# Will this change to a Trainium2 kernel pass its check?

The kernel runs 3 model parts in a row (w2v, aftf, olmo1) on the 8 cores of one Trainium2 chip. It is written with Tile and Bass and kept as a source tree under src/, which a build step joins into one file. The check builds it, runs it in the instruction-level simulator with the race detector on, and compares the outputs with a reference. The source before the change passes.

## The change

~~~diff
--- a/src/aftf/own.py
+++ b/src/aftf/own.py
@@ -12,8 +12,8 @@
     def __init__(self, env, space, x, w_o, mix):
         self.env, self.space, self.w_o, self.own = env, space, w_o, mix
         wide = [P, KT, OWN]
-        self.res, self.z = space.tile(wide, F32, "aftf_res"), space.tile(wide, F32, "aftf_z")
-        self.zb, self.h = space.tile(wide, BF16, "aftf_zb"), space.tile(wide, BF16, "aftf_h2")
+        self.res, self.zb = space.tile(wide, F32, "aftf_res"), space.tile(wide, BF16, "aftf_zb")
+        self.z, self.h = space.tile(wide, F32, "aftf_z"), space.tile(wide, BF16, "aftf_h2")
         env.nc.gpsimd.tensor_tensor(self.res[:], x, env.cols["aftf_b_o"].unsqueeze(2).broadcast_to(wide), ALU.add)
         cols = env.cols
         self.norm = FeatureNorm(env, space, 4, self.z[:], self.zb, EPS, "aftf_fn2", cols["aftf_g_m"])
@@ -26,7 +26,7 @@
         for block in self.w_o:
             block.done()
         return first
-    def second_norm(self):
+    def second_norm(self, fill):
         cols, wide = self.env.cols, [P, KT, OWN]
         load = tables.switch(self.env, tables.LOGEXP)
         self.norm.mean()
--- a/src/aftf/plan.py
+++ b/src/aftf/plan.py
@@ -13,47 +13,53 @@
         env = self.env
         env.cols.load(env, env.hold, 7, "rest", VECTORS + more_vectors, env.nc.sync)
         self.near = Near(env, side)
-    def enter(self, x, space, land):
+    def enter(self, x, space, land, w2v):
         env, self.x, self.space = self.env, x, space
         load = tables.switch(env, tables.LOGEXP)
         norm = own.first_norm(env, space, x)
         h = space.tile([P, KT, OWN], BF16, "aftf_h")
         self.mixed = space.tile([P, TOKENS], BF16, "aftf_mix")
         norm.mean()
-        norm.variance(load, then=tables.GELU)
+        w2v.turn_next()
+        norm.variance(load)
+        w2v.root()
+        tables.switch(env, tables.GELU)
         own.gather_norm(env, norm, h, land)
+        w2v.norm_rest()
         self.features = Features(env, space.over(), self.weights, land, self.near.turned)
     def keys(self):
         self.features.keys()
         self.env.stream.more(2, self.features.first)
         return self.features.first
-    def mix(self, land):
+    def mix(self, land, fill):
         f = self.features
         f.values()
         f.turn_keys()
+        fill(1)
         f.denominator()
         f.gates()
         f.turn_values()
+        fill(1)
         f.mix(self.mixed[:])
         self.env.links.scatter([(land[:], self.mixed[:])], "R p (S a) -> S p R a")
     def project(self, land):
         self.own = own.Own(self.env, self.space.over(), self.x, self.weights.w_o, land)
-        self.env.stream.more(2, self.own.project())
-    def second_norm(self, land):
-        self.own.second_norm()
+        self.env.stream.more(3, self.own.project())
+    def second_norm(self, land, fill):
+        self.own.second_norm(fill)
         self.env.links.gather_halves(land, self.own.h)
         self.shared = SharedMlp(self.env, self.own.space.over(), self.weights, land, self.env.cols["aftf_b_mup"])
     def mlp(self, land, fold, rest):
         env, m = self.env, self.shared
         m.biases()
-        fold.step(18)
-        env.stream.more(3, m.up())
-        fold.step(4)
+        fold.step(8)
+        env.stream.more(4, m.up())
+        fold.step(8)
         m.down()
         m.send(land)
         rest()
-        fold.step(20)
+        fold.step(24)
         y = env.hold.tile([P, KT, OWN], BF16, "y1")
-        env.stream.more(1, m.add_up(land, self.own.z, y))
+        env.stream.more(2, m.add_up(land, self.own.z, y))
         return y
 
--- a/src/common/mlp.py
+++ b/src/common/mlp.py
@@ -13,9 +13,9 @@
     return loads
 class Pass:
     LEAD = 2
-    def __init__(self, env, blocks, h, b_up, acc, banks, space, js=range(HID // BLOCK), cols=slice(None), release=True):
+    def __init__(self, env, blocks, h, b_up, acc, banks, space, js=range(HID // BLOCK), cols=slice(None), release=True, opens=True):
         n = cols.stop - cols.start
-        self.env, self.blocks, self.h, self.b_up, self.acc, self.cols, self.release = env, blocks, h, b_up, acc, cols, release
+        self.env, self.blocks, self.h, self.b_up, self.acc, self.cols, self.release, self.opens = env, blocks, h, b_up, acc, cols, release, opens
         self.tiles, self.at = [j * TILES + i for j in js for i in range(TILES)], 0
         name = f"mlp{cols.start}_{self.tiles[0]}"
         self.new_ups = lambda: [env.arena.bank(b, [P, n], F32, f"{name}_up{b}") for b in banks]
@@ -57,7 +57,7 @@
         self.touched += [self.blocks[2 * j + 1].slot, hid, *self.acc.held]
         wait(nc.tensor, self.act, self.gelu_at.get(n))
         for m in range(KT):
-            start = t == 0 and self.acc.opens_bank(m)
+            start = self.opens and t == 0 and self.acc.opens_bank(m)
             w = self.blocks[2 * j + 1].view[:, i, m * P : (m + 1) * P]
             last = nc.tensor.matmul(self.acc[m][:, self.cols], w, hid[:], start=start, stop=t == HID_TILES - 1, skip_group_check=True)
         self.pe.up(last)
--- a/src/common/norm.py
+++ b/src/common/norm.py
@@ -27,46 +27,50 @@
         names, self.taken = self.taken, []
         return {t: (minus[:, i : i + 1], rstd[:, i : i + 1]) for i, t in enumerate(names)}
 class FeatureNorm:
-    def __init__(self, env, space, bank, z, zb, eps, name, gain=None, bias=None):
+    def __init__(self, env, space, bank, z, zb, eps, name, gain=None, bias=None, kept=None):
         self.env, self.z, self.zb, self.eps, self.n, self.gain, self.bias = env, z, zb, eps, z.shape[2], gain, bias
-        wide = [P, KT, self.n]
+        kept, wide = kept or space, [P, KT, self.n]
         parts = 2 if self.n > P else 1
         self.parts = [slice(i * KT // parts, (i + 1) * KT // parts) for i in range(parts)]
-        self.c = space.tile(wide, F32, f"{name}_centred")
-        self.cg = self.c if gain is None else space.tile(wide, F32, f"{name}_gained")
+        self.c = kept.tile(wide, F32, f"{name}_centred")
         self.sq = space.tile(wide, BF16, f"{name}_square")
-        self.rstd = space.tile([P, self.n], F32, f"{name}_rstd")
+        self.rstd = kept.tile([P, self.n], F32, f"{name}_rstd")
         self.stat = lambda what: env.arena.bank(bank, [P, self.n], F32, f"{name}_{what}")
     def _average(self, x, what):
         out = self.stat(what)
         for k in range(KT):
             self.env.nc.tensor.matmul(out[:], self.env.consts.mean[:], x[:, k, :], start=k == 0, stop=k == KT - 1)
         return out
-    def _spread(self, row):
-        return row.unsqueeze(1).broadcast_to([P, KT // len(self.parts), self.n])
+    def _columns(self, column, half):
+        return column[:, half].unsqueeze(2).broadcast_to([P, KT // len(self.parts), self.n])
     def mean(self):
         nc, mean = self.env.nc, self._average(self.zb, "mean")
+        row = mean[:].unsqueeze(1).broadcast_to([P, KT // len(self.parts), self.n])
         for half in self.parts:
-            nc.vector.tensor_tensor(self.c[:, half, :], self.z[:, half, :], self._spread(mean[:]), ALU.subtract)
+            nc.vector.tensor_tensor(self.c[:, half, :], self.z[:, half, :], row, ALU.subtract)
             nc.scalar.activation(self.sq[:, half, :], self.c[:, half, :], ACT.Square)
+    def gained(self):
         for half in self.parts if self.gain is not None else ():
-            g = self.gain[:, half].unsqueeze(2).broadcast_to([P, KT // len(self.parts), self.n])
-            nc.vector.tensor_tensor(self.cg[:, half, :], self.c[:, half, :], g, ALU.mult)
-    def variance(self, load=None, then=None):
-        var = self._average(self.sq, "var")
-        first, last = inverse_std(self.env, self.rstd[:], var[:], self.eps)
+            self.env.nc.vector.tensor_tensor(self.c[:, half, :], self.c[:, half, :], self._columns(self.gain, half), ALU.mult)
+    def spread(self):
+        self.var = self._average(self.sq, "var")
+    def root(self, load=None, then=None):
+        first, last = inverse_std(self.env, self.rstd[:], self.var[:], self.eps)
         if load is not None:
             keep_behind(self.env, first, load)
         return tables.switch(self.env, then, behind=last) if then else None
+    def variance(self, load=None, then=None):
+        self.spread()
+        self.gained()
+        return self.root(load, then)
     def finish(self, out):
-        nc = self.env.nc
+        nc, row = self.env.nc, self.rstd[:].unsqueeze(1).broadcast_to([P, KT // len(self.parts), self.n])
         for half in self.parts:
-            nc.vector.tensor_tensor(out[:, half, :], self.cg[:, half, :], self._spread(self.rstd[:]), ALU.mult)
-        for k in range(KT if self.bias is not None else 0):
-            if k < KT // 2:
-                nc.scalar.activation(out[:, k, :], out[:, k, :], ACT.Identity, bias=self.bias[:, k : k + 1])
-            else:
-                nc.vector.tensor_scalar(out[:, k, :], out[:, k, :], self.bias[:, k : k + 1], None, ALU.add)
+            product = out if self.bias is None else self.c
+            last = nc.vector.tensor_tensor(product[:, half, :], self.c[:, half, :], row, ALU.mult)
+        for half in self.parts if self.bias is not None else ():
+            last = nc.vector.tensor_tensor(out[:, half, :], self.c[:, half, :], self._columns(self.bias, half), ALU.add)
+        return last
 def bias_through(env, bank, weights, shift, own, out, name):
     tiles = out.shape[1]
     ps = env.arena.bank(bank, [P, tiles], F32, f"{name}_ps")
--- a/src/common/project.py
+++ b/src/common/project.py
@@ -13,9 +13,9 @@
             m = slice(i * self.per, min((i + 1) * self.per, KT))
             if m.start < KT:
                 fn(bank[:, : m.stop - m.start, :], m)
-def project(env, acc, weights, act):
+def project(env, acc, weights, act, ms=range(KT)):
     first = None
-    for m in range(KT):
+    for m in ms:
         for k in range(KT):
             mm = env.nc.tensor.matmul(acc[m], weights(k)[:, m * P : (m + 1) * P], act(k), start=k == 0, stop=k == KT - 1)
             first = first or mm
--- a/src/olmo1/glu.py
+++ b/src/olmo1/glu.py
@@ -27,12 +27,12 @@
                 self._silu(i)
                 self._mult(i)
         return start
-    def rest(self):
+    def rest(self, tiles):
         env, nc = self.env, self.env.nc
         pe, act, dve = (env.counters[n] for n in ("pe", "act", "dve"))
         silu_at, mult_at = {}, {}
         with section(env, "glu", pe, act, dve) as done:
-            for i in range(2, HID_TILES):
+            for i in tiles:
                 wait(nc.tensor, act, silu_at.get(i - 2))
                 gate = pe.up(self._products(i, 0)[-1])
                 wait(nc.tensor, dve, mult_at.get(i - 2))
@@ -48,7 +48,7 @@
             free(done, pe, [*self.unit, *self.sides[0], *self.sides[1]])
             free(done, act, [*self.sides[0], *self.silus])
             free(done, dve, [*self.sides[1], *self.silus, self.hid])
-        for block in self.blocks:
+        for block in self.blocks[: tiles.stop]:
             block.done()
         return self.hid
 class Down:
--- a/src/olmo1/plan.py
+++ b/src/olmo1/plan.py
@@ -1,7 +1,7 @@
 from src.common.base import BF16, D, P
 from src.common.rows import to_rows
 from src.olmo1 import entry, finish, glu
-from src.olmo1.config import OWN, ROW_TILES, WIDTH
+from src.olmo1.config import HID_TILES, OWN, ROW_TILES, WIDTH
 from src.olmo1.fold import Fold
 from src.olmo1.loads import Weights, loads
 from src.w2v.config import NEXT_BYTES_AT, REST_BYTES
@@ -16,10 +16,8 @@
         entry.norm_gather(self.env, self.space, y1, land)
         self.rows = to_rows(self.env, self.space, 4, y1[:], OWN, "y1", copies=2)
     def hidden(self, land):
-        self.fold.step(10)
         self.products = glu.Hidden(self.env, self.space, self.weights.glu, land)
         first = self.products.first()
-        self.fold.step(12)
         self.env.stream.resume(first)
         return first
     def send_rows(self, lands, behind):
@@ -27,7 +25,9 @@
         parts = lands.y1.rearrange("(r t) d -> r t d", t=OWN)
         return self.env.links.to_first([(lambda r: parts[r], self.rows[:, 0:D])], behind)
     def first_half(self):
-        self.hid = self.products.rest()
+        for i in range(2, HID_TILES, 2):
+            self.fold.step(8)
+            self.hid = self.products.rest(range(i, i + 2))
         self.parts = [self.space.tile([P, WIDTH], BF16, f"part{t}") for t in range(ROW_TILES)]
         self.down = glu.Down(self.env, self.weights.down, self.hid)
         return self.down.first(self.parts[0])
--- a/src/schedule.py
+++ b/src/schedule.py
@@ -33,20 +33,19 @@
             aftf.near.exponentials()
             w2v.project(lands.mix)
             w2v.mlp()
-            aftf.enter(w2v.next_tokens(), w2v.space.over(), lands.h1)
-            w2v.fill(8)
-            w2v.turn_next()
+            aftf.enter(w2v.next_tokens(), w2v.space.over(), lands.h1, w2v)
+            w2v.fill(6)
             aftf.near.turn()
             aftf.features.biases()
             odd_sent = w2v.send_next(y0, aftf.keys())
-            aftf.mix(lands.mix1)
+            aftf.mix(lands.mix1, w2v.fill)
             env.links.arrive(odd_sent, [y0])
             w2v.fill(6)
             aftf.project(lands.mix1)
         with session(env, SecondLands(env, y0), 12) as lands:
             fold = olmo1.start_fold(aftf.own.space)
-            aftf.second_norm(lands.h2)
-            w2v.fill(8)
+            aftf.second_norm(lands.h2, w2v.fill)
+            w2v.fill(11)
             y1 = aftf.mlp(lands.share, fold, w2v.finish)
             olmo1.enter(y1, lands.unit)
             first = olmo1.hidden(lands.unit)
--- a/src/w2v/config.py
+++ b/src/w2v/config.py
@@ -17,6 +17,5 @@
 HEAD_ROWS = 1024
 REST_BYTES = 2 * 2048
 NEXT_BYTES_AT = 34 * 1024
-FULL = 2
 VECTORS = ["w2v_b_o", "w2v_g_m", "w2v_b_m", "w2v_b_up", "w2v_b_down"]
 
--- a/src/w2v/own.py
+++ b/src/w2v/own.py
@@ -1,7 +1,7 @@
 import concourse.bass as bass
-from src.common import tables
 from src.common.base import ALU, BF16, D, F32, KT, P
 from src.common.norm import FeatureNorm
+from src.common.order import wait_for
 from src.common.project import Accumulators, project
 from src.common.rows import from_rows
 from src.w2v.config import EPS, EVEN, HEAD_ROWS, ODD, OWN, TAIL
@@ -22,23 +22,23 @@
     for parity, at in ((0, TAIL), (1, TAIL + EVEN)):
         nc.vector.tensor_tensor(out[:, :, at : at + EVEN], ps[:, :, parity::2], b.unsqueeze(2).broadcast_to([P, KT, EVEN]), ALU.add)
     return out
-def out_project(env, w_o, own, res, z, zb):
-    nc = env.nc
-    acc = Accumulators(env, (0, 1, 2), OWN, "w2v_o_ps")
-    first = project(env, acc, lambda k: w_o[k // 4].view[:, k % 4, :], lambda k: own[:, k, :])
-    def add(ps, m):
-        nc.vector.tensor_tensor(z[:, m, :], ps, res[:, m, :], ALU.add)
-        nc.scalar.copy(zb[:, m, :], z[:, m, :])
-    acc.drain(add)
-    env.stream.resume(first)
-    for block in w_o:
-        block.done()
-def add_bias(env, z):
+class Part:
+    def __init__(self, env, w_o, mix, res, z, cols, banks, stat, space, kept, name):
+        n = cols.stop - cols.start
+        self.env, self.w_o, self.mix, self.z, self.res = env, w_o, mix, z[:, :, cols], res[:, :, cols]
+        self.cols, self.acc = cols, Accumulators(env, banks, n, f"{name}_o_ps")
+        self.zb = space.tile([P, KT, n], BF16, f"{name}_zb")
+        gain, bias = env.cols["w2v_g_m"], env.cols["w2v_b_m"]
+        self.norm = FeatureNorm(env, space, stat, self.z, self.zb, EPS, name, gain, bias, kept)
+    def project(self, ms=range(KT)):
+        return project(self.env, self.acc, lambda k: self.w_o[k // 4].view[:, k % 4, :], lambda k: self.mix[:, k, self.cols], ms)
+    def add(self):
+        nc = self.env.nc
+        self.acc.drain(lambda ps, m: nc.vector.tensor_tensor(self.z[:, m, :], ps, self.res[:, m, :], ALU.add))
+        nc.scalar.copy(self.zb[:], self.z)
+    def finish(self, h):
+        return self.norm.finish(h[:, :, self.cols])
+def add_bias(env, z, behind):
     bias = env.cols["w2v_b_down"]
-    env.nc.gpsimd.tensor_tensor(z[:], z[:], bias.unsqueeze(2).broadcast_to([P, KT, OWN]), ALU.add)
-def norm(env, space, z, zb, out):
-    fn = FeatureNorm(env, space, 3, z[:], zb, EPS, "w2v_fn", env.cols["w2v_g_m"], env.cols["w2v_b_m"])
-    fn.mean()
-    fn.variance(then=tables.GELU)
-    fn.finish(out)
+    wait_for(env, env.nc.gpsimd.tensor_tensor(z[:], z[:], bias.unsqueeze(2).broadcast_to([P, KT, OWN]), ALU.add), behind)
 
--- a/src/w2v/plan.py
+++ b/src/w2v/plan.py
@@ -1,12 +1,12 @@
+from src.common import tables
 from src.common.base import BF16, F32, KT, P
 from src.common.mlp import Pass
 from src.common.project import Accumulators
 from src.aftf.config import W2V_BYTES
 from src.w2v import output, own
 from src.w2v.attend import attend
-from src.w2v.config import FULL, NEXT, NEXT_BYTES_AT, OWN, REST, REST_BYTES, VECTORS
+from src.w2v.config import NEXT, NEXT_BYTES_AT, OWN, REST, REST_BYTES, VECTORS
 from src.w2v.loads import Weights, loads
-BLOCKS = 8
 ACC_BANKS = (5, 6, 7)
 class W2v:
     def __init__(self, env):
@@ -17,32 +17,52 @@
         def small_loads():
             env.cols.load(env, env.hold, 6, "w2v", VECTORS, env.nc.sync)
             more_loads()
-            self.rows = own.load_rows(env, side)
+            self.side = side.sub(4096)
+            self.rows = own.load_rows(env, self.side.over())
         attend(env, small_loads, land)
         env.cols.turn(env, "w2v")
     def project(self, land):
-        env, self.space = self.env, self.env.arena.space("work")
+        env, w_o, self.space = self.env, self.weights.w_o, self.env.arena.space("work")
         self.z = self.space.tile([P, KT, OWN], F32, "w2v_z")
         self.h = self.space.tile([P, KT, OWN], BF16, "w2v_h2")
         self.hids = [self.space.sub(1024) for _ in range(2)]
         scratch = self.space.over()
         assert scratch.at - env.arena.base["work"] == W2V_BYTES
-        zb = scratch.tile([P, KT, OWN], BF16, "w2v_zb")
         res = own.residual(env, scratch, *self.rows)
-        own.out_project(env, self.weights.w_o, land, res, self.z, zb)
-        self.hids.insert(0, scratch.sub(1536))
-        own.norm(env, scratch, self.z, zb, self.h)
+        ahead = own.Part(env, w_o, land, res, self.z, NEXT, (0,), 3, scratch, None, "w2v_next")
+        self.behind = own.Part(env, w_o, land, res, self.z, REST, (1, 2), 4, scratch, self.side.over(), "w2v_rest")
+        first = ahead.project()
+        ahead.add()
+        self.behind.project(range(0, KT // 2))
+        ahead.norm.mean()
+        self.behind.project(range(KT // 2, KT))
+        env.stream.resume(first)
+        for block in w_o:
+            block.done()
+        env.stream.pause()
+        ahead.norm.variance(then=tables.GELU)
+        self.normed = ahead.finish(self.h)
     def mlp(self):
         env, b_up = self.env, (self.env.cols.tiles["w2v"], self.env.cols["w2v_b_up"])
         self.acc = Accumulators(env, ACC_BANKS, OWN, "w2v_acc")
-        def part(js, cols, banks, i, release):
-            return Pass(env, self.weights.mlp, self.h, b_up, self.acc, banks, self.hids[i], js, cols, release)
-        part(range(0, FULL), slice(0, OWN), (0, 1, 2), 0, True).run()
-        own.add_bias(env, self.z)
-        part(range(FULL, BLOCKS), NEXT, (0, 1, 2), 1, False).run()
-        env.stream.pause()
-        self.rest = part(range(FULL, BLOCKS), REST, (0, 1), 2, True)
+        def part(cols, banks, i, ahead):
+            return Pass(env, self.weights.mlp, self.h, b_up, self.acc, banks, self.hids[i], cols=cols, release=not ahead, opens=ahead)
+        ahead, norm = part(NEXT, (0, 3), 0, True), self.behind.norm
+        ahead.step(4)
+        self.behind.add()
+        ahead.step(4)
+        norm.mean()
+        ahead.step(4)
+        norm.spread()
+        norm.gained()
+        own.add_bias(env, self.z, self.normed)
+        ahead.run()
+        self.rest = part(REST, (0, 1), 1, False)
         output.add_up(env, self.acc, self.z, self.y, NEXT)
+    def root(self):
+        self.behind.norm.root()
+    def norm_rest(self):
+        self.behind.finish(self.h)
     def next_tokens(self):
         return self.y[:, :, NEXT]
     def fill(self, count):
~~~

## Review

The first hunk of the diff exchanges the places of aftf_zb and aftf_z in src/aftf/own.py, and FeatureNorm loses its gained tile. What does src/aftf/own.py read or write through these tiles before and after the norm?

~~~text
$ cat -n src/aftf/own.py | sed -n '1,60p'
1	from src.common import tables
2	from src.common.base import ALU, BF16, F32, KT, P
3	from src.common.norm import FeatureNorm
4	from src.common.project import Accumulators, project
5	from src.aftf.config import EPS, OWN
6	def first_norm(env, space, x):
7	    return FeatureNorm(env, space, 3, x, x, EPS, "aftf_fn", env.cols["aftf_g_a"])
8	def gather_norm(env, norm, h, land):
9	    norm.finish(h)
10	    env.links.gather([(land[:].rearrange("p r k t -> p r (k t)"), h[:].rearrange("p k t -> p (k t)"))], "R p f -> S p R f")
11	class Own:
12	    def __init__(self, env, space, x, w_o, mix):
13	        self.env, self.space, self.w_o, self.own = env, space, w_o, mix
14	        wide = [P, KT, OWN]
15	        self.res, self.z = space.tile(wide, F32, "aftf_res"), space.tile(wide, F32, "aftf_z")
16	        self.zb, self.h = space.tile(wide, BF16, "aftf_zb"), space.tile(wide, BF16, "aftf_h2")
17	        env.nc.gpsimd.tensor_tensor(self.res[:], x, env.cols["aftf_b_o"].unsqueeze(2).broadcast_to(wide), ALU.add)
18	        cols = env.cols
19	        self.norm = FeatureNorm(env, space, 4, self.z[:], self.zb, EPS, "aftf_fn2", cols["aftf_g_m"])
20	    def project(self):
21	        nc = self.env.nc
22	        acc = Accumulators(self.env, (3,), OWN, "aftf_o_ps")
23	        first = project(self.env, acc, lambda k: self.w_o[k // 4].view[:, k % 4, :], lambda k: self.own[:, k, :])
24	        acc.drain(lambda ps, m: nc.vector.tensor_tensor(self.z[:, m, :], ps, self.res[:, m, :], ALU.add))
25	        nc.scalar.copy(self.zb[:], self.z[:])
26	        for block in self.w_o:
27	            block.done()
28	        return first
29	    def second_norm(self):
30	        cols, wide = self.env.cols, [P, KT, OWN]
31	        load = tables.switch(self.env, tables.LOGEXP)
32	        self.norm.mean()
33	        self.norm.variance(load, then=tables.GELU)
34	        self.norm.finish(self.h)
35	        self.env.nc.gpsimd.tensor_tensor(self.z[:], self.z[:], cols["aftf_b_mdown"].unsqueeze(2).broadcast_to(wide), ALU.add)
~~~

Own takes res, z, zb and h from the space it is given, and line 34 writes h as the norm's output and line 35 reads and writes z after it; the caller's space is not shown here. The plan hunk gives own.space.over() to SharedMlp and raises stream.more from 1 to 2 around add_up. Where does SharedMlp in src/aftf/mlp.py place its tiles?

~~~text
$ cat -n src/aftf/mlp.py | sed -n '1,70p'
1	from src.common.base import ACT, ALU, BF16, CORES, F32, KT, P
2	from src.common.norm import bias_through
3	from src.common.section import free, section, wait
4	from src.aftf.config import HID_TILES, OWN, TOKENS, W2V_BYTES
5	class SharedMlp:
6	    def __init__(self, env, space, weights, h, b_up):
7	        self.env, self.weights, self.h, self.b_up = env, weights, h, b_up
8	        self.hid = space.tile([P, HID_TILES, TOKENS], BF16, "aftf_hid")
9	        work = env.arena.space("work", skip=W2V_BYTES)
10	        self.parts = [work.tile([P, CORES, KT // 2, OWN], BF16, f"aftf_part{i}") for i in range(2)]
11	        self.ups = [env.arena.bank(i, [P, TOKENS], F32, f"aftf_up_ps{i}") for i in range(HID_TILES)]
12	    def biases(self):
13	        env, up = self.env, self.weights.up.view
14	        shift = env.hold.tile([P, KT], BF16, "aftf_shift_m")
15	        env.nc.vector.tensor_copy(shift[:], env.cols["aftf_b_m"])
16	        self.bias = env.hold.tile([P, HID_TILES], F32, "aftf_up_bias")
17	        bias_through(env, 4, lambda i, k: up[:, k, i * P : (i + 1) * P], shift, self.b_up, self.bias[:], "aftf_up_bias")
18	    def up(self):
19	        nc, up, first = self.env.nc, self.weights.up.view, None
20	        for half in range(2):
21	            for i, ps in enumerate(self.ups):
22	                for k in range(half * KT // 2, (half + 1) * KT // 2):
23	                    act = self.h[half][:, :, k % (KT // 2), :]
24	                    mm = nc.tensor.matmul(ps[:], up[:, k, i * P : (i + 1) * P], act, start=k == 0, stop=k == KT - 1, skip_group_check=True)
25	                    first = first or mm
26	                if half:
27	                    nc.scalar.activation(self.hid[:, i, :], ps[:], ACT.Gelu_apprx_tanh, bias=self.bias[:, i : i + 1])
28	        self.weights.up.done()
29	        return first
30	    def down(self):
31	        env, nc, weights = self.env, self.env.nc, self.weights.down
32	        pe, act = env.counters["pe"], env.counters["act"]
33	        banks = [env.arena.bank(b, [P, TOKENS], F32, f"aftf_down_ps{b}") for b in range(HID_TILES)]
34	        emptied = {}
35	        with section(env, "aftf_down", pe, act) as done:
36	            for m in range(KT):
37	                ps, (half, at) = banks[m % len(banks)], divmod(m, KT // 2)
38	                wait(nc.tensor, act, emptied.get(m - len(banks)))
39	                for i in range(HID_TILES):
40	                    w = weights.view[:, i, m * P : (m + 1) * P]
41	                    last = nc.tensor.matmul(ps[:], w, self.hid[:, i, :], start=i == 0, stop=i == HID_TILES - 1)
42	                wait(nc.scalar, pe, pe.up(last))
43	                copy = nc.scalar.copy(self.parts[half][:, :, at, :], ps[:].rearrange("p (s t) -> p s t", t=OWN))
44	                emptied[m] = act.up(copy)
45	                if at == KT // 2 - 1:
46	                    free(done, act, [self.parts[half]])
47	            free(done, pe, [self.hid, weights.slot, *banks])
48	            free(done, act, banks)
49	        weights.done()
50	    def send(self, lands):
51	        flat = "p s m t -> p s (m t)"
52	        self.env.links.scatter([(land[:], part[:].rearrange(flat)) for land, part in zip(lands, self.parts)], "R p S a -> S p R a")
53	    def add_up(self, lands, z, y):
54	        nc, ps, first = self.env.nc, self.env.arena.bank(4, [P, 2, KT // 2 * OWN], F32, "aftf_sum_ps"), None
55	        for half, land in enumerate(lands):
56	            for r in range(CORES):
57	                mm = nc.tensor.matmul(ps[:, half], self.env.consts.identity[:], land[:, r, :], start=r == 0, stop=r == CORES - 1)
58	                first = first or mm
59	        nc.vector.tensor_tensor(y[:].rearrange("p m t -> p (m t)"), ps[:].rearrange("p h c -> p (h c)"), z[:].rearrange("p m t -> p (m t)"), ALU.add)
60	        return first
~~~

SharedMlp puts both aftf_part tiles in work after W2V_BYTES, so their reach against aftf_z must be worked out. Open hazards: aftf_part over aftf_z; PSUM opening by NEXT alone for REST; side space holding REST centred values; and, from the olmo1 hunk, rest() split into pairs with block.done repeated. What does glu.py clear or reuse at each section boundary?

~~~text
$ cat -n src/olmo1/glu.py | sed -n '1,80p'
1	from src.common.base import ACT, ALU, BANK, BF16, F32, KT, P
2	from src.common.section import free, section, wait
3	from src.olmo1.config import HID_TILES, SENDERS, TOKENS, WIDTH
4	class Hidden:
5	    def __init__(self, env, space, blocks, unit):
6	        self.env, self.blocks, self.unit = env, blocks, unit
7	        self.hid = space.tile([P, HID_TILES, TOKENS], BF16, "olmo_hid")
8	        self.silus = [space.tile([P, TOKENS], F32, f"silu{i}") for i in range(2)]
9	        self.sides = [[env.arena.bank(2 * side + i, [P, TOKENS], F32, f"glu_ps{side}{i}") for i in range(2)] for side in range(2)]
10	    def _products(self, i, side, ks=range(KT)):
11	        w, c = self.blocks[i // 2 * 2 + side].view, slice((i % 2) * P, (i % 2) * P + P)
12	        ps, half = self.sides[side][i % 2], KT // 2
13	        def product(k):
14	            act = self.unit[k // half][:, 0:SENDERS, k % half, :]
15	            return self.env.nc.tensor.matmul(ps[:], w[:, k, c], act, start=k == 0, stop=k == KT - 1, skip_group_check=True)
16	        return [product(k) for k in ks]
17	    def _silu(self, i):
18	        return self.env.nc.scalar.activation(self.silus[i % 2][:], self.sides[0][i % 2][:], ACT.Silu)
19	    def _mult(self, i):
20	        return self.env.nc.vector.tensor_tensor(self.hid[:, i, :], self.silus[i % 2][:], self.sides[1][i % 2][:], ALU.mult)
21	    def first(self):
22	        both = [(i, side) for i in range(2) for side in range(2)]
23	        start = [self._products(i, side, range(KT // 2))[0] for i, side in both][0]
24	        for i, side in both:
25	            self._products(i, side, range(KT // 2, KT))
26	            if side:
27	                self._silu(i)
28	                self._mult(i)
29	        return start
30	    def rest(self):
31	        env, nc = self.env, self.env.nc
32	        pe, act, dve = (env.counters[n] for n in ("pe", "act", "dve"))
33	        silu_at, mult_at = {}, {}
34	        with section(env, "glu", pe, act, dve) as done:
35	            for i in range(2, HID_TILES):
36	                wait(nc.tensor, act, silu_at.get(i - 2))
37	                gate = pe.up(self._products(i, 0)[-1])
38	                wait(nc.tensor, dve, mult_at.get(i - 2))
39	                up = pe.up(self._products(i, 1)[-1])
40	                wait(nc.scalar, dve, mult_at.get(i - 2))
41	                wait(nc.scalar, pe, gate)
42	                silu_at[i] = act.up(self._silu(i))
43	                wait(nc.vector, act, silu_at[i])
44	                wait(nc.vector, pe, up)
45	                mult_at[i] = dve.up(self._mult(i))
46	                if i % 2:
47	                    free(done, pe, [b.slot for b in self.blocks[i - 1 : i + 1]])
48	            free(done, pe, [*self.unit, *self.sides[0], *self.sides[1]])
49	            free(done, act, [*self.sides[0], *self.silus])
50	            free(done, dve, [*self.sides[1], *self.silus, self.hid])
51	        for block in self.blocks:
52	            block.done()
53	        return self.hid
54	class Down:
55	    def __init__(self, env, blocks, hid):
56	        self.env, self.blocks, self.hid = env, blocks, hid
57	    def _products(self, t, c, ps):
58	        rows, cols = slice(t * P, (t + 1) * P), slice(c * BANK, (c + 1) * BANK)
59	        def product(i):
60	            w = self.blocks[i // 2].view[:, i % 2, cols]
61	            return self.env.nc.tensor.matmul(ps[:], self.hid[:, i, rows], w, start=i == 0, stop=i == HID_TILES - 1)
62	        return [product(i) for i in range(HID_TILES)]
63	    def _banks(self, t):
64	        return [self.env.arena.bank(4 * (1 - t) + c, [P, BANK], F32, "down_ps") for c in range(WIDTH // BANK)]
65	    def first(self, part):
66	        nc, starts = self.env.nc, []
67	        for c, ps in enumerate(self._banks(0)):
68	            starts.append(self._products(0, c, ps)[-1])
69	            copy = nc.vector.tensor_copy if c % 2 else nc.scalar.copy
70	            copy(part[:, c * BANK : (c + 1) * BANK], ps[:])
71	        return starts[0]
72	    def second(self, part):
73	        env, nc, banks = self.env, self.env.nc, self._banks(1)
74	        pe, act, dve = (env.counters[n] for n in ("pe", "act", "dve"))
75	        with section(env, "down", pe, act, dve) as done:
76	            for c, ps in enumerate(banks):
77	                engine, copy, counter = (nc.vector, nc.vector.tensor_copy, dve) if c % 2 else (nc.scalar, nc.scalar.copy, act)
78	                wait(engine, pe, pe.up(self._products(1, c, ps)[-1]))
79	                counter.up(copy(part[:, c * BANK : (c + 1) * BANK], ps[:]))
80	            free(done, pe, [self.hid, *banks, *(b.slot for b in self.blocks)])
~~~

glu.py line 51 calls done on the blocks and lines 48 to 50 free the units, sides, silus and hid at each section end, so the split calls repeat both; lines 36, 38 and 40 lose the waits over a section boundary. Where are section, free, done, the stream counts, sub, over, opens_bank, the sizes in the config files and the fold steps defined?

~~~text
$ grep -rnE 'def (done|section|free|wait|sub|over|space|bank|opens_bank|more|resume|pause|wait_for|keep_behind|step|inverse_std|switch|run|start_fold|held)\b|^(OWN|TOKENS|W2V_BYTES|HID_TILES|KT|D|P|NEXT|REST|EVEN|TAIL|KEYS|BLOCK|TILES|BANK|CORES|HID)( =|, )' src
src/olmo1/config.py:2:TOKENS = 256
src/olmo1/config.py:5:HID = 1024
src/olmo1/config.py:6:HID_TILES = HID // P
src/olmo1/config.py:7:OWN = 64
src/olmo1/plan.py:11:    def start_fold(self, space):
src/olmo1/fold.py:8:    def step(self, count):
src/schedule.py:24:def run(tc, ins, outs):
src/common/norm.py:4:def inverse_std(env, out, var, eps):
src/common/section.py:10:def section(env, name, *counters):
src/common/section.py:16:def free(done, counter, tiles, value=None):
src/common/section.py:21:def wait(engine, counter, value):
src/common/base.py:3:P = 128
src/common/base.py:4:CORES = 8
src/common/base.py:5:D = 1024
src/common/base.py:6:KT = D // P
src/common/base.py:15:BANK = 512
src/common/arena.py:23:    def space(self, zone, skip=0, size=None):
src/common/arena.py:27:    def bank(self, number, shape, dtype, name):
src/common/arena.py:51:    def sub(self, size):
src/common/arena.py:56:    def over(self):
src/common/stream.py:13:    def done(self):
src/common/stream.py:49:    def pause(self):
src/common/stream.py:51:    def more(self, count, gate):
src/common/stream.py:55:    def resume(self, gate):
src/common/tables.py:5:def switch(env, name, behind=None):
src/common/mlp.py:4:HID = 4096
src/common/mlp.py:5:BLOCK = 512
src/common/mlp.py:6:TILES = BLOCK // P
src/common/mlp.py:7:HID_TILES = HID // P
src/common/mlp.py:26:    def run(self):
src/common/mlp.py:28:    def step(self, count):
src/common/order.py:5:def wait_for(env, later, earlier):
src/common/order.py:10:def keep_behind(env, later, earlier):
src/common/project.py:9:    def opens_bank(self, m):
src/aftf/config.py:2:TOKENS = 512
src/aftf/config.py:3:TILES = TOKENS // P
src/aftf/config.py:4:OWN = 64
src/aftf/config.py:6:HID_TILES = 4
src/aftf/config.py:7:W2V_BYTES = 9728
src/w2v/config.py:2:TOKENS = 1280
(46 lines in all)
~~~

The aftf sizes are OWN 64, TOKENS 512 and W2V_BYTES 9728; the grep also placed done, pause, more and resume in src/common/stream.py. The diff raises more() from 2 to 3, 3 to 4 and 1 to 2, and repeats done. What does done do when repeated, and what slot and queue order do more, pause and resume set?

~~~text
$ cat -n src/common/stream.py | sed -n '1,75p'
1	from src.common.arena import SLOTS
2	from src.common.base import P
3	from src.common.order import wait_for
4	SLOT = 4096
5	class Block:
6	    def __init__(self, stream, srcs):
7	        self.stream, self.srcs, self.views, self.slot, self.over = stream, srcs, None, None, False
8	        assert all(s.shape[0] == P for s in srcs) and sum(s.shape[1] * s.shape[2] for s in srcs) <= SLOT
9	    @property
10	    def view(self):
11	        (one,) = self.views
12	        return one
13	    def done(self):
14	        self.stream.release(self)
15	def fetch(env, sem, tile, transfers, queue=None, behind=None):
16	    with env.tc.tile_critical(name="fetch", done={(sem, 16 * len(transfers)): [tile]}):
17	        wait_for(env, env.tc.active_crit_inst, behind)
18	        for dst, src in transfers:
19	            (queue or env.nc.sync).dma_start(dst, src).then_inc(sem, 16)
20	class Stream:
21	    def __init__(self, env, slots):
22	        self.env, self.slots, self.blocks, self.loaded, self.freed = env, slots, [], 0, 0
23	        self.sems = [env.tc.alloc_semaphore(f"slot{i}") for i in range(SLOTS)]
24	        self.gate, self.paused, self.lent = None, True, 0
25	    def lend(self):
26	        self.lent += 1
27	        return self.sems[SLOTS - self.lent]
28	    def plan(self, loads):
29	        new = [Block(self, src if isinstance(src, list) else [src]) for src in loads]
30	        self.blocks += new
31	        return new
32	    def fill(self, upto):
33	        while self.loaded < min(upto, len(self.blocks)):
34	            block = self.blocks[self.loaded]
35	            slot, at, block.views = self.slots(), 0, []
36	            block.slot = slot
37	            for src in block.srcs:
38	                _, k, n = src.shape
39	                block.views.append(slot[:, at : at + k * n].rearrange("p (k n) -> p k n", k=k))
40	                at += k * n
41	            fetch(self.env, self.sems[self.loaded % SLOTS], slot, list(zip(block.views, block.srcs)), behind=self.gate)
42	            self.loaded += 1
43	    def release(self, block):
44	        block.over = True
45	        while self.freed < len(self.blocks) and self.blocks[self.freed].over:
46	            self.freed += 1
47	        if not self.paused:
48	            self.fill(self.freed + SLOTS)
49	    def pause(self):
50	        self.paused = True
51	    def more(self, count, gate):
52	        self.gate = gate
53	        assert self.loaded + count <= self.freed + SLOTS
54	        self.fill(self.loaded + count)
55	    def resume(self, gate):
56	        self.paused, self.gate = False, gate
57	        self.fill(self.freed + SLOTS)
58	def row_tiles(w):
59	    return w[:, :].rearrange("(k p) n -> p k n", p=P)
60	def row_runs(w):
61	    return w[:, :].rearrange("(p k) n -> p k n", p=P)
~~~

done sets over, advances freed and, unless the stream is paused, fills up to freed plus SLOTS, so repeating it is harmless, and more() asserts loaded plus count against freed plus SLOTS. NEXT now keeps each block of the MLP without release. The stream imports SLOTS from src/common/arena.py: how many slots are there, and how do sub, over and bank place tiles and reserve bytes?

~~~text
$ cat -n src/common/arena.py | sed -n '1,75p'
1	from math import prod
2	from concourse import mybir
3	from src.common.base import KIB
4	SLOT_BYTES = 8 * KIB
5	SLOTS = 17
6	ZONES = dict(hold=11 * KIB, lands=24 * KIB + 512, work=36 * KIB, ring=SLOTS * SLOT_BYTES)
7	SIDE = 12 * KIB
8	LIMIT = 207 * KIB + 768
9	ALIGN = 32
10	BANK_BYTES = 2 * KIB
11	class Arena:
12	    def __init__(self, stack, tc):
13	        assert sum(ZONES.values()) <= LIMIT, sum(ZONES.values())
14	        self.sbuf = stack.enter_context(tc.sbuf_pool(name="arena", bufs=1))
15	        self.psum = stack.enter_context(tc.psum_pool(name="banks", bufs=1))
16	        self.base, at = {}, 0
17	        for name, size in ZONES.items():
18	            self.base[name] = at
19	            at += size
20	    @staticmethod
21	    def base_of_slot(n):
22	        return n * SLOT_BYTES
23	    def space(self, zone, skip=0, size=None):
24	        end = self.base[zone] + (ZONES[zone] if size is None else skip + size)
25	        assert end <= self.base[zone] + ZONES[zone]
26	        return Space(self, zone, self.base[zone] + skip, end)
27	    def bank(self, number, shape, dtype, name):
28	        assert number * BANK_BYTES + prod(shape[1:]) * mybir.dt.size(dtype) <= 8 * BANK_BYTES
29	        return self.psum.tile(shape, dtype, name=name, offset=number * BANK_BYTES)
30	    def banks(self, numbers, shape, dtype, name):
31	        return Turns(lambda i: self.bank(numbers[i % len(numbers)], shape, dtype, name))
32	class Turns:
33	    def __init__(self, make):
34	        self.make, self.count = make, 0
35	    def __call__(self):
36	        self.count += 1
37	        return self.make(self.count - 1)
38	class Space:
39	    def __init__(self, arena, zone, at, end):
40	        self.arena, self.zone, self.at, self.end = arena, zone, at, end
41	    def _take(self, shape, dtype):
42	        at, size = self.at, prod(shape[1:]) * mybir.dt.size(dtype)
43	        self.at += -(-size // ALIGN) * ALIGN
44	        assert self.at <= self.end, f"{self.zone}: {self.at - self.end} bytes too many"
45	        return at
46	    def tile(self, shape, dtype, name):
47	        return self.arena.sbuf.tile(shape, dtype, name=name, offset=self._take(shape, dtype))
48	    def turns(self, n, shape, dtype, name):
49	        places = [self._take(shape, dtype) for _ in range(n)]
50	        return Turns(lambda i: self.arena.sbuf.tile(shape, dtype, name=name, offset=places[i % n]))
51	    def sub(self, size):
52	        at = self.at
53	        self.at += -(-size // ALIGN) * ALIGN
54	        assert self.at <= self.end
55	        return Space(self.arena, self.zone, at, self.at)
56	    def over(self):
57	        return Space(self.arena, self.zone, self.at, self.end)
~~~

There are 17 slots; w_o free leaves 17 loads, and aftf res ends at 17152 and z begins at 18176, against the part end 9728 + 2 x 4096 = 17920 if aftf starts at 9728. The w2v hunk puts the tiles of load_rows and the kept tiles of the REST norm in side.sub(4096). Where does side lie, what else takes it, and which pause, more and resume frame the loads?

~~~text
$ grep -rnE 'SIDE|\bside\b.*(tile|sub|over|space|Near|rows|loads)|stream\.(more|resume|pause|plan|lend|fill)|Stream\(|\.slots|"ring"|W2V_BYTES|NEXT_BYTES_AT|^(NEXT|REST|TAIL|EVEN|ODD|OWN|BLOCK)\b.*=|HID_TILES =|= .*slice\(' src
src/olmo1/config.py:6:HID_TILES = HID // P
src/olmo1/config.py:7:OWN = 64
src/olmo1/plan.py:7:from src.w2v.config import NEXT_BYTES_AT, REST_BYTES
src/olmo1/plan.py:10:        self.env, self.weights = env, Weights(env.stream.plan(loads(env.ins)))
src/olmo1/plan.py:15:        self.space = self.env.arena.space("work", skip=REST_BYTES, size=NEXT_BYTES_AT - REST_BYTES)
src/olmo1/plan.py:23:        self.env.stream.resume(first)
src/olmo1/glu.py:11:        w, c = self.blocks[i // 2 * 2 + side].view, slice((i % 2) * P, (i % 2) * P + P)
src/olmo1/glu.py:58:        rows, cols = slice(t * P, (t + 1) * P), slice(c * BANK, (c + 1) * BANK)
src/olmo1/loads.py:7:        c = slice(b * PAIR, (b + 1) * PAIR)
src/schedule.py:3:from src.common.arena import SIDE, SLOTS, Arena
src/schedule.py:22:    env.stream = Stream(env, env.arena.space("ring").turns(SLOTS, [P, SLOT], BF16, "slot"))
src/schedule.py:30:            side = env.arena.space("lands", skip=SIDE)
src/schedule.py:31:            w2v.attend(lands.mix, side, lambda: aftf.small_loads(side, olmo1_config.VECTORS))
src/common/norm.py:34:        self.parts = [slice(i * KT // parts, (i + 1) * KT // parts) for i in range(parts)]
src/common/arena.py:7:SIDE = 12 * KIB
src/common/stream.py:22:        self.env, self.slots, self.blocks, self.loaded, self.freed = env, slots, [], 0, 0
src/common/stream.py:35:            slot, at, block.views = self.slots(), 0, []
src/common/mlp.py:5:BLOCK = 512
src/common/mlp.py:7:HID_TILES = HID // P
src/common/project.py:13:            m = slice(i * self.per, min((i + 1) * self.per, KT))
src/aftf/config.py:4:OWN = 64
src/aftf/config.py:6:HID_TILES = 4
src/aftf/config.py:7:W2V_BYTES = 9728
src/aftf/mlp.py:4:from src.aftf.config import HID_TILES, OWN, TOKENS, W2V_BYTES
src/aftf/mlp.py:9:        work = env.arena.space("work", skip=W2V_BYTES)
src/aftf/plan.py:11:        self.env, self.weights = env, Weights(env.stream.plan(loads(env.ins)))
src/aftf/plan.py:28:        self.env.stream.more(2, self.features.first)
src/aftf/plan.py:41:        self.env.stream.more(2, self.own.project())
src/aftf/plan.py:50:        env.stream.more(3, m.up())
src/aftf/plan.py:57:        env.stream.more(1, m.add_up(land, self.own.z, y))
src/aftf/features.py:54:            c = slice(r * P, TOKENS)
src/w2v/config.py:13:TAIL, EVEN, ODD = 32, 64, 64
src/w2v/config.py:14:OWN = TAIL + EVEN + ODD
src/w2v/config.py:15:REST = slice(0, TAIL + EVEN)
src/w2v/config.py:16:NEXT = slice(TAIL + EVEN, OWN)
src/w2v/config.py:19:NEXT_BYTES_AT = 34 * 1024
src/w2v/plan.py:4:from src.aftf.config import W2V_BYTES
src/w2v/plan.py:7:from src.w2v.config import FULL, NEXT, NEXT_BYTES_AT, OWN, REST, REST_BYTES, VECTORS
src/w2v/plan.py:13:        self.env, self.weights = env, Weights(env.stream.plan(loads(env.ins)))
src/w2v/plan.py:15:    def attend(self, land, side, more_loads):
(47 lines in all)
~~~

side is lands from byte 12288, and more() gates the loads counted from 17 at the pause. New hazards: w2v_rest_var on bank 4 lives from spread in mlp until root in enter, with turn_next between; and fill(1) now splits the features' steps while REST owns banks 0, 1 and acc 5 to 7. Who takes each PSUM bank, and does a taker lie in those spans?

~~~text
$ grep -rnE '(arena|self)\.banks?\(|Accumulators\(|_rows\(|bias_through\(|stat\(|cols\.turn|def (turn|values|keys|denominator|gates|mix|biases|turn_\w+|send_next|exponentials)\(' src
src/olmo1/plan.py:17:        self.rows = to_rows(self.env, self.space, 4, y1[:], OWN, "y1", copies=2)
src/olmo1/plan.py:25:    def send_rows(self, lands, behind):
src/olmo1/finish.py:11:    ps = env.arena.bank(4 + t, [P, OUT], F32, "share_ps")
src/olmo1/glu.py:9:        self.sides = [[env.arena.bank(2 * side + i, [P, TOKENS], F32, f"glu_ps{side}{i}") for i in range(2)] for side in range(2)]
src/olmo1/glu.py:64:        return [self.env.arena.bank(4 * (1 - t) + c, [P, BANK], F32, "down_ps") for c in range(WIDTH // BANK)]
src/schedule.py:32:            env.cols.turn(env, "rest")
src/schedule.py:54:            y1_sent = olmo1.send_rows(lands, first)
src/common/norm.py:39:        self.stat = lambda what: env.arena.bank(bank, [P, self.n], F32, f"{name}_{what}")
src/common/norm.py:41:        out = self.stat(what)
src/common/norm.py:70:def bias_through(env, bank, weights, shift, own, out, name):
src/common/norm.py:72:    ps = env.arena.bank(bank, [P, tiles], F32, f"{name}_ps")
src/common/warm.py:5:    ps = env.arena.bank(bank, [P, BANK], F32, "warm_ps")
src/common/arena.py:31:        return Turns(lambda i: self.bank(numbers[i % len(numbers)], shape, dtype, name))
src/common/mlp.py:21:        self.new_ups = lambda: [env.arena.bank(b, [P, n], F32, f"{name}_up{b}") for b in banks]
src/common/project.py:6:        self.held = [env.arena.bank(b, [P, self.per, n], F32, f"{name}{i}") for i, b in enumerate(numbers)]
src/common/rows.py:2:def to_rows(env, space, bank, y, tokens, name, copies=1):
src/common/rows.py:4:    ps = env.arena.bank(bank, [tokens, KT, P], BF16, f"{name}_ps")
src/common/rows.py:11:def from_rows(env, bank, x, tokens, name):
src/common/rows.py:12:    ps = env.arena.bank(bank, [P, KT, tokens], BF16, f"{name}_ps")
src/common/columns.py:19:    def turn(self, env, group):
src/common/columns.py:21:        ps = env.arena.bank(bank, [P, total], BF16, f"turn_{group}")
src/aftf/near.py:13:    def exponentials(self):
src/aftf/near.py:20:    def turn(self):
src/aftf/near.py:22:            ps = self.env.arena.bank(3 + r % 2, [P, TILES, P], BF16, "near_turn")
src/aftf/mlp.py:11:        self.ups = [env.arena.bank(i, [P, TOKENS], F32, f"aftf_up_ps{i}") for i in range(HID_TILES)]
src/aftf/mlp.py:12:    def biases(self):
src/aftf/mlp.py:17:        bias_through(env, 4, lambda i, k: up[:, k, i * P : (i + 1) * P], shift, self.b_up, self.bias[:], "aftf_up_bias")
src/aftf/mlp.py:33:        banks = [env.arena.bank(b, [P, TOKENS], F32, f"aftf_down_ps{b}") for b in range(HID_TILES)]
src/aftf/mlp.py:54:        nc, ps, first = self.env.nc, self.env.arena.bank(4, [P, 2, KT // 2 * OWN], F32, "aftf_sum_ps"), None
src/aftf/plan.py:26:    def keys(self):
src/aftf/plan.py:30:    def mix(self, land):
src/aftf/own.py:22:        acc = Accumulators(self.env, (3,), OWN, "aftf_o_ps")
src/aftf/features.py:12:    def biases(self):
src/aftf/features.py:17:        bias_through(env, 4, lambda j, k: kvq[j][:, k, :], shift, env.cols["aftf_b_k", 3], self.bias[:], "kvq_bias")
src/aftf/features.py:19:        ps = self.env.arena.bank(bank, [P, TOKENS], F32, f"aftf_proj{j}")
src/aftf/features.py:24:    def keys(self):
src/aftf/features.py:31:    def values(self):
src/aftf/features.py:34:    def gates(self):
src/aftf/features.py:41:        ps = self.env.arena.bank(bank, [P, TILES, P], BF16, f"{name}_turn")
src/aftf/features.py:45:    def turn_keys(self):
(78 lines in all)
~~~

The first 40 matches show near_turn on banks 3 and 4, bias and sum on 4; the w2v bank of turn_next was past them, so that is still open. REST centred values and rstd now stay in lands, behind Near's tiles in side, until finish. Which tiles are placed in the lands zone, in side and in the olmo1 and fold spaces, with what sizes?

~~~text
$ grep -rnE '"lands"|class \w*(Lands|Fold)|lands?\w*\.tile|side\.|side\b.*\.tile|space\.(tile|turns)\(|skip=|WIDTH =|SENDERS =|to_rows\(.*[0-9]|from_rows\(.*[0-9]|fold\.step' src
src/olmo1/config.py:4:WIDTH = 2048
src/olmo1/config.py:8:SENDERS = TOKENS // OWN
src/olmo1/plan.py:15:        self.space = self.env.arena.space("work", skip=REST_BYTES, size=NEXT_BYTES_AT - REST_BYTES)
src/olmo1/plan.py:17:        self.rows = to_rows(self.env, self.space, 4, y1[:], OWN, "y1", copies=2)
src/olmo1/plan.py:19:        self.fold.step(10)
src/olmo1/plan.py:22:        self.fold.step(12)
src/olmo1/plan.py:31:        self.parts = [self.space.tile([P, WIDTH], BF16, f"part{t}") for t in range(ROW_TILES)]
src/olmo1/fold.py:3:class Fold:
src/olmo1/fold.py:7:        self.second = space.turns(4, [P, PAIR], BF16, "fold_second")
src/olmo1/finish.py:5:    res = space.tile([P, ROW_TILES, OUT], BF16, "olmo_res")
src/olmo1/glu.py:7:        self.hid = space.tile([P, HID_TILES, TOKENS], BF16, "olmo_hid")
src/olmo1/glu.py:8:        self.silus = [space.tile([P, TOKENS], F32, f"silu{i}") for i in range(2)]
src/olmo1/entry.py:6:    unit = space.tile([P, KT, OWN], BF16, "olmo_unit")
src/schedule.py:30:            side = env.arena.space("lands", skip=SIDE)
src/common/norm.py:11:        self.stats = space.turns(turns, [P, 2, stats], F32, "row_stats")
src/common/norm.py:12:        self.mv = space.turns(turns, [P, most, aggr], F32, "row_mv")
src/common/norm.py:13:        self.minus = space.turns(turns, [P, most], F32, "row_minus")
src/common/norm.py:14:        self.rstd = space.turns(turns, [P, most], F32, "row_rstd")
src/common/norm.py:35:        self.c = space.tile(wide, F32, f"{name}_centred")
src/common/norm.py:36:        self.cg = self.c if gain is None else space.tile(wide, F32, f"{name}_gained")
src/common/norm.py:37:        self.sq = space.tile(wide, BF16, f"{name}_square")
src/common/norm.py:38:        self.rstd = space.tile([P, self.n], F32, f"{name}_rstd")
src/common/arena.py:23:    def space(self, zone, skip=0, size=None):
src/common/mlp.py:22:        self.hids = [space.tile([P, n], BF16, f"{name}_hid{i}") for i in range(self.LEAD + 2)]
src/common/lands.py:3:    return [space.tile([P, CORES, KT // 2, 64], BF16, f"{name}{i}") for i in range(2)]
src/common/lands.py:4:class FirstLands:
src/common/lands.py:6:        space = env.arena.space("lands")
src/common/lands.py:7:        self.mix = space.tile([P, CORES, 160], BF16, "land_mix")
src/common/lands.py:8:        self.h1 = space.tile([P, CORES, KT, 64], BF16, "land_h1")
src/common/lands.py:9:        self.mix1 = space.tile([P, CORES, 64], BF16, "land_mix1")
src/common/lands.py:13:class SecondLands:
src/common/lands.py:15:        nc, space = env.nc, env.arena.space("lands")
src/common/lands.py:17:        self.share = [space.tile([P, CORES, KT // 2 * 64], BF16, f"land_part{i}") for i in range(2)]
src/common/rows.py:2:def to_rows(env, space, bank, y, tokens, name, copies=1):
src/common/rows.py:7:    out = space.tile([tokens, copies * D], BF16, f"{name}_rows")
src/common/consts.py:7:        self.identity = space.tile([P, P], BF16, "identity")
src/common/consts.py:9:        self.mean = space.tile([P, P], BF16, "mean_matrix")
src/common/consts.py:13:            self.eps[e] = space.tile([P, 1], F32, f"eps{e}")
src/common/columns.py:11:        stage = space.tile([total, P], BF16, f"rows_{group}")
src/aftf/near.py:7:        self.pos = space.tile([P, TILES, TOKENS], BF16, "pos")
(79 lines in all)
~~~

mix, h1 and mix1 in FirstLands sum to 2560 + 8192 + 1024 = 11776, below 12288, and mlp.py line 22 makes LEAD + 2 = 4 hid tiles, so NEXT and REST need 512 and 768 bytes of 1024. Each more() turns on how many blocks the REST steps free: when does Pass free and finish a block, and what guards its banks?

~~~text
$ cat -n src/common/mlp.py | sed -n '14,72p'
14	class Pass:
15	    LEAD = 2
16	    def __init__(self, env, blocks, h, b_up, acc, banks, space, js=range(HID // BLOCK), cols=slice(None), release=True):
17	        n = cols.stop - cols.start
18	        self.env, self.blocks, self.h, self.b_up, self.acc, self.cols, self.release = env, blocks, h, b_up, acc, cols, release
19	        self.tiles, self.at = [j * TILES + i for j in js for i in range(TILES)], 0
20	        name = f"mlp{cols.start}_{self.tiles[0]}"
21	        self.new_ups = lambda: [env.arena.bank(b, [P, n], F32, f"{name}_up{b}") for b in banks]
22	        self.hids = [space.tile([P, n], BF16, f"{name}_hid{i}") for i in range(self.LEAD + 2)]
23	        self.pe, self.act = env.counters["pe"], env.counters["act"]
24	    def left(self):
25	        return len(self.tiles) + self.LEAD - self.at
26	    def run(self):
27	        self.step(self.left())
28	    def step(self, count):
29	        steps, over = range(self.at, self.at + min(count, self.left())), []
30	        self.at += len(steps)
31	        self.gelu_at, self.touched, self.gelus = {}, [], []
32	        self.ups = self.new_ups()
33	        with section(self.env, "mlp", self.pe, self.act) as done:
34	            for n in steps:
35	                if n < len(self.tiles):
36	                    self._up(n)
37	                if n >= self.LEAD:
38	                    over += self._down(done, n - self.LEAD)
39	            free(done, self.pe, [t for t in self.touched if not any(t is b.slot for b in over)])
40	            free(done, self.act, self.gelus)
41	        for block in over:
42	            block.done()
43	    def _up(self, n):
44	        nc, t, ps, hid = self.env.nc, self.tiles[n], self.ups[n % len(self.ups)], self.hids[n % len(self.hids)]
45	        (j, i), act = divmod(t, TILES), self.h[:, :, self.cols]
46	        self.touched += [self.blocks[2 * j].slot, self.h, ps]
47	        self.gelus += [ps, hid, self.b_up[0]]
48	        wait(nc.tensor, self.act, self.gelu_at.get(n - len(self.ups)))
49	        for k in range(KT):
50	            w = self.blocks[2 * j].view[:, k, i * P : (i + 1) * P]
51	            last = nc.tensor.matmul(ps[:], w, act[:, k, :], start=k == 0, stop=k == KT - 1)
52	        wait(nc.scalar, self.pe, self.pe.up(last))
53	        self.gelu_at[n] = self.act.up(nc.scalar.activation(hid[:], ps[:], ACT.Gelu_apprx_tanh, bias=self.b_up[1][:, t : t + 1]))
54	    def _down(self, done, n):
55	        nc, t, hid = self.env.nc, self.tiles[n], self.hids[n % len(self.hids)]
56	        j, i = divmod(t, TILES)
57	        self.touched += [self.blocks[2 * j + 1].slot, hid, *self.acc.held]
58	        wait(nc.tensor, self.act, self.gelu_at.get(n))
59	        for m in range(KT):
60	            start = t == 0 and self.acc.opens_bank(m)
61	            w = self.blocks[2 * j + 1].view[:, i, m * P : (m + 1) * P]
62	            last = nc.tensor.matmul(self.acc[m][:, self.cols], w, hid[:], start=start, stop=t == HID_TILES - 1, skip_group_check=True)
63	        self.pe.up(last)
64	        if not (self.release and i == TILES - 1):
65	            return []
66	        pair = self.blocks[2 * j : 2 * j + 2]
67	        free(done, self.pe, [b.slot for b in pair if any(t is b.slot for t in self.touched)])
68	        return pair
~~~

Lines 64 to 68 free a pair after its last down and LEAD is 2, so fill(6) frees 2 blocks and more(2) at 17 loaded passes with 19 against 19. The turn_next bank and the fold's block use remain open. Which bank does turn_next give to_rows, and which slot view does each fold step write?

~~~text
$ grep -rnE 'to_rows\(|def (turn_next|send_next|fill|finish|step|root)\(|self\.second|gpsimd|divmod|PAIR|self\.at\b|next_rows|\.rows =|stop_fold|return self\.rows' src
src/olmo1/config.py:11:PAIR = 2 * P
src/olmo1/plan.py:17:        self.rows = to_rows(self.env, self.space, 4, y1[:], OWN, "y1", copies=2)
src/olmo1/fold.py:2:from src.olmo1.config import PAIR
src/olmo1/fold.py:7:        self.second = space.turns(4, [P, PAIR], BF16, "fold_second")
src/olmo1/fold.py:8:    def step(self, count):
src/olmo1/fold.py:11:            w, part = self.blocks[b].view, self.second()
src/olmo1/loads.py:2:from src.olmo1.config import HID, HID_TILES, PAIR
src/olmo1/loads.py:6:    for b in range(HID // PAIR):
src/olmo1/loads.py:7:        c = slice(b * PAIR, (b + 1) * PAIR)
src/olmo1/loads.py:12:        n = 2 * HID // PAIR
src/common/norm.py:61:    def finish(self, out):
src/common/arena.py:40:        self.arena, self.zone, self.at, self.end = arena, zone, at, end
src/common/arena.py:42:        at, size = self.at, prod(shape[1:]) * mybir.dt.size(dtype)
src/common/arena.py:43:        self.at += -(-size // ALIGN) * ALIGN
src/common/arena.py:44:        assert self.at <= self.end, f"{self.zone}: {self.at - self.end} bytes too many"
src/common/arena.py:52:        at = self.at
src/common/arena.py:53:        self.at += -(-size // ALIGN) * ALIGN
src/common/arena.py:54:        assert self.at <= self.end
src/common/arena.py:55:        return Space(self.arena, self.zone, at, self.at)
src/common/arena.py:57:        return Space(self.arena, self.zone, self.at, self.end)
src/common/stream.py:32:    def fill(self, upto):
src/common/mlp.py:19:        self.tiles, self.at = [j * TILES + i for j in js for i in range(TILES)], 0
src/common/mlp.py:25:        return len(self.tiles) + self.LEAD - self.at
src/common/mlp.py:28:    def step(self, count):
src/common/mlp.py:29:        steps, over = range(self.at, self.at + min(count, self.left())), []
src/common/mlp.py:30:        self.at += len(steps)
src/common/mlp.py:45:        (j, i), act = divmod(t, TILES), self.h[:, :, self.cols]
src/common/mlp.py:56:        j, i = divmod(t, TILES)
src/common/rows.py:2:def to_rows(env, space, bank, y, tokens, name, copies=1):
src/common/exchange.py:39:                    wait_for(env, env.nc.gpsimd.dma_start(dst(0), src), behind)
src/common/exchange.py:54:                wait_for(env, env.nc.gpsimd.dma_start(out, land), behind)
src/aftf/near.py:8:        self.rows = space.tile([P, TILES, TOKENS], BF16, "near_rows")
src/aftf/near.py:19:        nc.gpsimd.affine_select(near[:], near[:], pattern=pattern, compare_op=ALU.is_ge, fill=0.0, base=0, channel_multiplier=1)
src/aftf/mlp.py:37:                ps, (half, at) = banks[m % len(banks)], divmod(m, KT // 2)
src/aftf/own.py:17:        env.nc.gpsimd.tensor_tensor(self.res[:], x, env.cols["aftf_b_o"].unsqueeze(2).broadcast_to(wide), ALU.add)
src/aftf/own.py:35:        self.env.nc.gpsimd.tensor_tensor(self.z[:], self.z[:], cols["aftf_b_mdown"].unsqueeze(2).broadcast_to(wide), ALU.add)
src/aftf/features.py:10:        self.rows = {n: space.tile([P, TILES, P], BF16, f"{n}_rows") for n in ("num", "den")}
src/aftf/features.py:36:        nc.gpsimd.tensor_scalar(half[:], self.bias[:, 2:3], 0.5, None, ALU.mult)
src/aftf/features.py:38:        nc.gpsimd.tensor_scalar(self.gate[:], self.gate[:], 1.0, 0.5, ALU.add, ALU.mult)
src/w2v/mixing.py:13:        self.rows = space.turns(2, [P, HEADS, E], BF16, "mix_rows")
(61 lines in all)
~~~

No turn_next, root or bank of it appeared; fold.py line 11 takes a block's view, but its block order was not shown. By the diff the NEXT steps are in src/w2v/plan.py, and w2v's turn_next and fill are called from src/aftf/plan.py and src/schedule.py. Which bank, if any, does that file give to turn_next while w2v_rest_var lives on bank 4, and what does finish use?

~~~text
$ cat -n src/w2v/plan.py | sed -n '12,70p'
12	    def __init__(self, env):
13	        self.env, self.weights = env, Weights(env.stream.plan(loads(env.ins)))
14	        self.y = env.hold.tile([P, KT, OWN], BF16, "y0")
15	    def attend(self, land, side, more_loads):
16	        env = self.env
17	        def small_loads():
18	            env.cols.load(env, env.hold, 6, "w2v", VECTORS, env.nc.sync)
19	            more_loads()
20	            self.rows = own.load_rows(env, side)
21	        attend(env, small_loads, land)
22	        env.cols.turn(env, "w2v")
23	    def project(self, land):
24	        env, self.space = self.env, self.env.arena.space("work")
25	        self.z = self.space.tile([P, KT, OWN], F32, "w2v_z")
26	        self.h = self.space.tile([P, KT, OWN], BF16, "w2v_h2")
27	        self.hids = [self.space.sub(1024) for _ in range(2)]
28	        scratch = self.space.over()
29	        assert scratch.at - env.arena.base["work"] == W2V_BYTES
30	        zb = scratch.tile([P, KT, OWN], BF16, "w2v_zb")
31	        res = own.residual(env, scratch, *self.rows)
32	        own.out_project(env, self.weights.w_o, land, res, self.z, zb)
33	        self.hids.insert(0, scratch.sub(1536))
34	        own.norm(env, scratch, self.z, zb, self.h)
35	    def mlp(self):
36	        env, b_up = self.env, (self.env.cols.tiles["w2v"], self.env.cols["w2v_b_up"])
37	        self.acc = Accumulators(env, ACC_BANKS, OWN, "w2v_acc")
38	        def part(js, cols, banks, i, release):
39	            return Pass(env, self.weights.mlp, self.h, b_up, self.acc, banks, self.hids[i], js, cols, release)
40	        part(range(0, FULL), slice(0, OWN), (0, 1, 2), 0, True).run()
41	        own.add_bias(env, self.z)
42	        part(range(FULL, BLOCKS), NEXT, (0, 1, 2), 1, False).run()
43	        env.stream.pause()
44	        self.rest = part(range(FULL, BLOCKS), REST, (0, 1), 2, True)
45	        output.add_up(env, self.acc, self.z, self.y, NEXT)
46	    def next_tokens(self):
47	        return self.y[:, :, NEXT]
48	    def fill(self, count):
49	        self.rest.step(count)
50	    def finish(self):
51	        self.rest.run()
52	        output.add_up(self.env, self.acc, self.z, self.y, REST)
53	        self.rest_rows = output.turn_rest(self.env, self.env.arena.space("work", size=REST_BYTES), self.y)
54	    def turn_next(self):
55	        self.next_rows = output.turn_next(self.env, self.env.arena.space("work", skip=NEXT_BYTES_AT), self.y)
56	    def send_next(self, land, behind):
57	        return output.send_next(self.env, self.next_rows, land, behind)
58	    def send_rest(self, land, behind):
59	        return output.send_rest(self.env, self.rest_rows, land, behind)
~~~

plan.py gives turn_next its work bytes at 34 KiB but leaves its bank to output.turn_next, so those lines did not show the bank; finish uses the first 4096 work bytes. More_loads precedes load_rows at lines 19 and 20, so REST bytes follow Near. The bank stays open, as do the features' banks around fill(1). Does the changed kernel pass the check?

## Verdict

1. Dropping the gained tile moves aftf Own down 2048 bytes. If enter starts at 9728, c, sq, rstd, h and mix (2048+1024+256+1024+1024) put res at 15104, zb at 17152, z at 18176. aftf_part ends at 9728+2x4096=17920 (aftf/mlp.py:9-10), so z, read at line 59, stays clear; the old order would have put z at 17152.
2. NEXT frees no MLP block. Likely 16 MLP and 5 aftf blocks: 17 slots give 17 loads at the pause. Pass lines 64-68 with LEAD 2 free 2, 6 and 10 blocks after 6, 14 and 25 steps; more() reaches 19, 22 and 26 against 19, 23 and 27 (stream.py:53). The last reaches 28, likely below 38.
3. REST starts nothing: mlp.py:60 opened by bank before as well, so NEXT likely opens the whole bank; PSUM semantics were not read.
4. Kept REST tiles need 3072+384 of 4096 bytes in side, behind Near; first lands end at 11776, before 12288.
5. Repeated block.done sets over again and, unless the stream is paused, fills up to freed plus SLOTS (stream.py:43-48). Split GLU sections likely get their lost waits from Tile; section.py was not read.
6. Fold steps still total 64; fold order was not read.
7. Open: the turn_next bank against w2v_rest_var on 4, and feature banks around fill(1). Both are weighed as likely safe.

Forecast: passes.

## The check

~~~text
tile_stack_w2v_aftf_olmo1.py: 44 modules, 1566 lines
Relative error of output 0 in the simulator: 3.322e-03
Relative error of output 1 in the simulator: 4.329e-03
Relative error of output 2 in the simulator: 5.381e-03
1 passed
~~~

## What the pass rests on

The check passed, so no open hazard fired. An aftf_part tile is 8 x 4 x 64 x 2 = 4096 bytes, so the end 17920 is 9728 + 2 x 4096. The order of zb and z in own.py keeps z beyond that end. How does Tile treat a tile read after an overlapping tile was allocated?

~~~text
$ grep -rnE 'overlap|tile slot|def release|auto.?release|released|last (use|access|read)' lib/concourse/tile.py
(library or docs, not printed)
~~~

tile.py matched six lines, on views, collectives and pools at 78, 596, 751, 2147, 2149 and 2724, and did not show how an overlap of tiles is handled; the allocator is likely in the Rust stubs. In the files below lib/concourse, where are the tile slot, its release and the offset of a pool tile described?

~~~text
$ grep -rnE 'tile slot|offset: *(int|Optional)|offset=.*tile|overlapping (tile|alloc)|potentially conflicting|release.*(slot|tile)|implicit.*release' lib/concourse
(library or docs, not printed)
~~~

The matches name the offset parameter at tile_rust.pyi line 128 and, in tile_autobufs.py near 3885, a wait on a tile's release; none of the lines seen says what follows when the old tile is still used after an overlapping one is allocated. Do the docs pages state when a tile slot is released and when waiting for it becomes a deadlock?

~~~text
$ grep -rnE 'offset=|[Dd]eadlock|last (use|access|read)|tile slot|overlapping' docs
(library or docs, not printed)
~~~

02-tile.md lines 48 and 62 say that tiles placed with offset= may overlap, the first write to one waiting for the last use of those written before on its bytes, and that a single instruction reading one tile while writing another that shares its bytes ends the compile in a deadlock. With zb and z in the former order, z is at 17152 to 19200 and meets aftf_part1 at 13824 to 17920. Does the build then stop?

Own places aftf_zb before aftf_z, so z begins at 18176, beyond the end of aftf_part1 at 17920. With z first it begins at 17152 and shares 768 bytes with aftf_part1. add_up reads z at the end of the shared MLP, but down has to write aftf_part1 before that, and the scattered parts feed add_up. The write of aftf_part1 would wait for the release of z, which waits for add_up, which waits for the parts: the build should stop with a deadlock on the tile slot.

~~~diff
--- a/src/aftf/own.py
+++ b/src/aftf/own.py
@@ -12,8 +12,8 @@
     def __init__(self, env, space, x, w_o, mix):
         self.env, self.space, self.w_o, self.own = env, space, w_o, mix
         wide = [P, KT, OWN]
-        self.res, self.zb = space.tile(wide, F32, "aftf_res"), space.tile(wide, BF16, "aftf_zb")
-        self.z, self.h = space.tile(wide, F32, "aftf_z"), space.tile(wide, BF16, "aftf_h2")
+        self.res, self.z = space.tile(wide, F32, "aftf_res"), space.tile(wide, F32, "aftf_z")
+        self.zb, self.h = space.tile(wide, BF16, "aftf_zb"), space.tile(wide, BF16, "aftf_h2")
         env.nc.gpsimd.tensor_tensor(self.res[:], x, env.cols["aftf_b_o"].unsqueeze(2).broadcast_to(wide), ALU.add)
         cols = env.cols
         self.norm = FeatureNorm(env, space, 4, self.z[:], self.zb, EPS, "aftf_fn2", cols["aftf_g_m"])
~~~

Deadlock at the build is likely: Tile's scheduler should stop with aftf_part1 waiting for a slot while aftf_z is live on its bytes, and aftf_z's release waits for add_up, so that no core should run and no output should be compared.

~~~text
tile_stack_w2v_aftf_olmo1.py: 44 modules, 1566 lines
E   concourse.bass_interp.DeadlockException: Deadlock detected!
E   Tile aftf_part1_2939 (needed by I-6192, InstRemoteWaitInc from src/common/section.py:14) is waiting for a slot of tag 'offset=50176 bytes=4096 bufs=1 align_bytes=32' of pool 'arena' (bufs=1); live tiles on the bytes of that tag's free slots: aftf_z_2809.
E   If tiles on the same bytes must be live at the same time, give one of them other bytes, for example with offset= or a larger ring window.
Core 0 deadlocked waiting for tile slot aftf_part1_2939 (space=SB, bytes=524288, tag=Some("offset=50176 bytes=4096 bufs=1 align_bytes=32_arena_95")) in I-6192
(cores stuck: [0]; every core's waits and its program are in check.log)
1 failed
~~~

## Why

Without FeatureNorm's 2048-byte gained tile, Own's tiles in src/aftf/own.py lie that much lower: with enter's space starting at work byte 9728, aftf_res ends at 17152. With aftf_zb next, aftf_z begins at 18176, beyond 17920, where SharedMlp's two 4096-byte aftf_part tiles end. down writes the parts and send scatters them before add_up reads aftf_z. For tiles placed with offset=, 02-tile.md has a first write wait for the last use of tiles written earlier on its bytes. Putting aftf_z ahead of aftf_zb, and nothing else, stopped the build: aftf_part1 waited for a slot while aftf_z was live on its bytes. This isolates the placement, not the stream counts, banks or split GLU sections.

In these runs, aftf_z clear of aftf_part1 held, and aftf_z on its bytes with add_up's read still to come deadlocked.

Read before the verdict: src/aftf/own.py:1-60, src/aftf/mlp.py:1-70, src/olmo1/glu.py:1-80, src/common/stream.py:1-75, src/common/arena.py:1-75, src/common/mlp.py:14-72, src/w2v/plan.py:12-70.
